# Will this change to a Trainium2 kernel pass its check?

The kernel runs 3 model parts in a row (loftr, wavlm, wan) on the 8 cores of one Trainium2 chip. It is written with Tile and Bass and kept as a source tree under src/, which a build step joins into one file. The check builds it, runs it in the instruction-level simulator with the race detector on, and compares the outputs with a reference. The source before the change passes.

## The change

~~~diff
--- a/src/common/attend.py
+++ b/src/common/attend.py
@@ -1,13 +1,14 @@
 from concourse import mybir
 from src.common import softmax
 BF16 = mybir.dt.bfloat16
-def weights(h, k, *, score, banks, p, pT, neg, total, turn_banks):
+def weights(h, k, *, score, banks, p, pT, neg, total, turn_banks, fill):
     nc, pe, act, dve = h.nc, h.pe, h.act, h.dve
     scored = []
     for b, bank in enumerate(banks):
         for i in range(2):
             ins = score(2 * b + i, bank[:, i * 256 : (i + 1) * 256])
         scored.append(pe.up(ins))
+    fill(3)
     done = {}
     exps = {}
     def maxima(b):
@@ -29,6 +30,8 @@
         view = bank[:, 0:384].bitcast(BF16)
         for i in range(3):
             pair = part * 3 + i
+            if pair in (2, 4):
+                fill(1)
             pe.wait(dve, ready[pair // 2])
             for rt in range(2):
                 at = (i * 2 + rt) * 128
--- a/src/schedule.py
+++ b/src/schedule.py
@@ -82,19 +82,18 @@
     wavlm.feed_forward(h, k, w)
     x.scatter(*((flat(w[f"w_parts{c}"]), flat(w[f"w_part{c}"])) for c in range(2)))
     y0.send(x, l["l_ynat"], w["w_parts1"][:, :, :, :])
-    wan.modulation(h, k, n, 1)
-    x.gather((n["n_modg1"][:, :].rearrange("p (r c) -> p r c", r=8), n["n_msend1"][:, :]))
     wan.rope_tables(h, k, n)
-    wan.keep_warm(h, k, 14)
-    with s.block(h, "stream_cq1", gate=w["w_parts1"]):
-        wan_loads.square(s, n, ins, "cq", range(1, 2))
+    wan.keep_warm(h, k, 8)
+    with s.block(h, "stream_cq3", gate=w["w_parts1"]):
+        wan_loads.square(s, n, ins, "cq", range(3, 4))
     wavlm.finish(h, k, w)
     wan.input_norm(h, k, n, w)
     x.gather((flat(n["n_ng"]), flat3(n["n_wn"])))
-    wan.spread_rest(h, n)
-    wan.keep_warm(h, k, 20)
-    with s.block(h, "stream_cq3", gate=n["n_ng"]):
-        wan_loads.square(s, n, ins, "cq", range(2, 4))
+    wan.modulation(h, k, n, 1)
+    x.gather((n["n_modg1"][:, :].rearrange("p (r c) -> p r c", r=8), n["n_msend1"][:, :]))
+    wan.keep_warm(h, k, 10)
+    with s.block(h, "stream_cq1", gate=n["n_ng"]):
+        wan_loads.square(s, n, ins, "cq", range(1, 3))
         wan_loads.square(s, n, ins, "o", range(0, 2))
     wan.queries_keys(h, k, n)
     x.gather((n["n_sg"][:, :], n["n_srow"][:, :]), pattern="R p f -> S (R p) f")
@@ -109,6 +108,7 @@
     wan.self_attention(h, k, n)
     x.scatter((flat(n["n_recv"]), flat(n["n_send"])))
     wan.keep_warm(h, k, 14)
+    wan.spread_rest(h, n)
     wan.zeros(h, n)
     wavlm.rows_out(h, k, w)
     with s.block(h, "stream_last", gate=n["n_recv"]):
--- a/src/wan/tokens.py
+++ b/src/wan/tokens.py
@@ -34,6 +34,7 @@
         h, banks=h.bank[2:4], w=quarters(t, "o"), x=mix, bias=t["n_bias"][:, 0, :], pick=k["pick64"],
         ready=[lambda: pe.wait(dve, mixB), lambda: None])
     pe.holds(*(t[f"n_wo{q}"] for q in range(4)), t["n_recv"], at=done[1])
+    filler(h, k, h.bank[5])(3)
     x2 = gated(h, t, banks=h.bank[2:4], done=done, gate=GATE1, base=lambda b: y, out="n_x2")
     counts = []
     for b in range(2):
@@ -56,6 +57,7 @@
             kk = 6 * b + i
             ins = nc.tensor.matmul(total, lhsT=k["ones"][:, :], rhs=t["n_sq"][:, kk, :], start=kk == 0, stop=kk == KT - 1)
     act.wait(pe, pe.up(ins))
+    filler(h, k, h.bank[0])(4)
     scale = norms.rsqrt(h, t["n_rs"][:, :], total, 1.0 / D, EPS, factor=math.log(SCALE))
     dve.wait(act, scale)
     rs = t["n_rs"][:, :].unsqueeze(1).unsqueeze(1).to_broadcast([128, 3, 2, N])
@@ -75,7 +77,8 @@
             )
         return ins
     done = attend.weights(
-        h, k, score=score, banks=h.bank[0:3], p=t["n_p2"], pT=t["n_pT2"], neg=t["n_neg"], total=t["n_tot"], turn_banks=h.bank[3:5]
+        h, k, score=score, banks=h.bank[0:3], p=t["n_p2"], pT=t["n_pT2"], neg=t["n_neg"], total=t["n_tot"], turn_banks=h.bank[3:5],
+        fill=filler(h, k, h.bank[7]),
     )
     for part in range(2):
         bank = h.bank[part]
--- a/src/wavlm/attend.py
+++ b/src/wavlm/attend.py
@@ -1,5 +1,6 @@
 from concourse import mybir
 from src.common import attend
+from src.common.warm import filler
 from src.wavlm.config import N
 BF16 = mybir.dt.bfloat16
 def window_attention(h, k, t):
@@ -12,6 +13,7 @@
         )
     done = attend.weights(
         h, k, score=score, banks=h.bank[0:3], p=t["w_p"], pT=t["w_pT"], neg=t["w_neg"], total=t["w_sum"], turn_banks=h.bank[3:5],
+        fill=filler(h, k, h.bank[7]),
     )
     for part in range(2):
         bank = h.bank[part]
--- a/src/wavlm/layer.py
+++ b/src/wavlm/layer.py
@@ -24,7 +24,7 @@
 def attention(h, k, t):
     with h.section("wavlm_attend"):
         attend.window_attention(h, k, t)
-        h.pe.holds(*_names(t, "kg", "qbd", "pos", "p", "vn", "pT"), k["ident"], k["flip"], *h.bank[0:5])
+        h.pe.holds(*_names(t, "kg", "qbd", "pos", "p", "vn", "pT"), k["ident"], k["flip"], *h.bank[0:5], h.bank[7])
         h.act.holds(*_names(t, "p", "pT", "neg", "sum", "mixT"), *h.bank[0:5])
         h.dve.holds(*_names(t, "p", "pT", "neg", "sum", "mixT"), *h.bank[0:5])
 def close_attention(h, k, t, src, view):
~~~

## Review

The change adds filler calls to src/common/attend.py, moves modulation and spread_rest in src/schedule.py, and reorders the cq loads. In what order does src/schedule.py issue sections, gathers and stream blocks, and which gates do they carry?

~~~text
$ cat -n src/schedule.py | sed -n '1,80p'
1	from src.common import consts
2	from src.common.arena import Arena, BF16
3	from src.common.exchange import ROWS, Exchange
4	from src.common.lanes import Hands, Lane
5	from src.common.root import Rows
6	from src.common.stream import Stream
7	from src.loftr import front as loftr_front
8	from src.loftr import layer as loftr
9	from src.loftr import plan as loftr_plan
10	from src.loftr.config import NA, NB
11	from src.wan import layer as wan
12	from src.wan import loads as wan_loads
13	from src.wan import plan as wan_plan
14	from src.wavlm import layer as wavlm
15	from src.wavlm import plan as wavlm_plan
16	from src.wavlm import qkv as wavlm_loads
17	from src.wavlm.exchange import window
18	def flat(t, pattern="p a b c -> p a (b c)"):
19	    return t[:, :, :, :].rearrange(pattern)
20	def flat3(t):
21	    return t[:, :, :].rearrange("p a b -> p (a b)")
22	def run(tc, ins, outs):
23	    nc = tc.nc
24	    arena = Arena(nc)
25	    h = Hands(tc)
26	    s = Stream(tc)
27	    x = Exchange(tc)
28	    s.small, s.rows, s.late, s.bias = (Lane(tc, None, n) for n in ("small", "rows", "late", "bias"))
29	    k = arena.plan(consts.ROWS)
30	    l, w, n = arena.plan(loftr_plan.ROWS), arena.plan(wavlm_plan.ROWS), arena.plan(wan_plan.ROWS)
31	    ins = {name: v[:] for name, v in ins.items()}
32	    ins["table"] = nc.inline_tensor(consts.table_data(), name="table_in")[:, :]
33	    ins["percore"] = nc.inline_tensor(consts.per_core_data().reshape(8 * 128, consts.PER_CORE), name="percore_in")[:, :]
34	    y0, y1 = Rows(nc, "y0_all", NA + NB, BF16), Rows(nc, "y1_all", NA, BF16)
35	    loftr.opening(h, s, k, l, ins)
36	    with s.block(h, "stream_loftr", small=[s.late, s.bias]):
37	        wan_loads.mem_rows(s, n, ins)
38	        wan_loads.cross_columns(s, n, ins)
39	        wan_loads.bias_rows(s.late, nc.sync, n, ins)
40	        for rows in (y0, y1):
41	            rows.clear(s.bias, nc.sync, k["zero"])
42	    wavlm.zeros(h, k, w)
43	    x.scatter((l["l_got"][:, :], l["l_send"][:, :]), pattern=ROWS)
44	    with s.block(h, "stream_loftr_o", gate=l["l_got"]):
45	        loftr_front.later_loads(s, l, ins, ("o",))
46	    loftr.queries(h, k, l)
47	    loftr.prefix(h, k, l)
48	    x.scatter((l["l_pab"][:, :], l["l_pre"][:, :]), pattern=ROWS)
49	    loftr.inside(h, k, l)
50	    wan.mem_columns(h, k, n)
51	    with s.block(h, "stream_wavlm", gate=l["l_pab"], small=[s.late, s.bias]):
52	        loftr_front.later_loads(s, l, ins, ("mup", "mdown"))
53	        wavlm_loads.bias_loads(s.bias, nc.sync, w, ins)
54	        wavlm_loads.loads(s, w, ins, ("k", "v", "q"))
55	        wavlm_loads.small_loads(h, s.late, nc.sync, k, w, ins)
56	        wan_loads.vector_rows(h, s.late, nc.sync, k["rows2"], ins)
57	    loftr.closing(h, k, l, n)
58	    loftr.feed_forward(h, k, l)
59	    wavlm.project(h, s, k, w, l["l_y"], l["l_y"][:, :, 0:NA])
60	    window(x, w)
61	    loftr.rows_out(h, k, l)
62	    wan.keep_warm(h, k, 16)
63	    with s.block(h, "stream_raw", gate=w["w_vn"]):
64	        wavlm_loads.loads(s, w, ins, ("o",))
65	        wan_loads.mod_columns(h, s, n, ins, 0)
66	        wavlm_loads.ffn_loads(s, w, ins)
67	        wan_loads.slot_columns(h, s, n, ins)
68	    wavlm.attention(h, k, w)
69	    wavlm.vector_table(h, k, w)
70	    wan.cond(h, k, n)
71	    wan.modulation(h, k, n, 0)
72	    x.gather((n["n_modg0"][:, :].rearrange("p (r c) -> p r c", r=8), n["n_msend0"][:, :]))
73	    wavlm.close_attention(h, k, w, l["l_y"], l["l_y"][:, :, 0:NA])
74	    x.gather(*((flat(w[f"w_xg{c}"]), flat3(w[f"w_nb{c}"])) for c in range(2)))
75	    wan.spread(h, k, n)
76	    wan.fold(h, n, range(0, 6))
77	    wan.keep_warm(h, k, 14)
78	    with s.block(h, "stream_mod", gate=w["w_xg1"], small=[s.late]):
79	        wan_loads.late_small(h, s.late, nc.sync, n, ins)
80	        wan_loads.mod_columns(h, s, n, ins, 1)
~~~

Lines 1 to 80 showed the arena plans, the streams and the order up to stream_mod, whose mod_columns part 1 load stands at line 80. In what order do the sections, gathers and stream blocks of lines 81 to 140 stand before the change?

~~~text
$ cat -n src/schedule.py | sed -n '80,145p'
80	        wan_loads.mod_columns(h, s, n, ins, 1)
81	        wan_loads.square(s, n, ins, "cq", range(0, 1))
82	    wavlm.feed_forward(h, k, w)
83	    x.scatter(*((flat(w[f"w_parts{c}"]), flat(w[f"w_part{c}"])) for c in range(2)))
84	    y0.send(x, l["l_ynat"], w["w_parts1"][:, :, :, :])
85	    wan.modulation(h, k, n, 1)
86	    x.gather((n["n_modg1"][:, :].rearrange("p (r c) -> p r c", r=8), n["n_msend1"][:, :]))
87	    wan.rope_tables(h, k, n)
88	    wan.keep_warm(h, k, 14)
89	    with s.block(h, "stream_cq1", gate=w["w_parts1"]):
90	        wan_loads.square(s, n, ins, "cq", range(1, 2))
91	    wavlm.finish(h, k, w)
92	    wan.input_norm(h, k, n, w)
93	    x.gather((flat(n["n_ng"]), flat3(n["n_wn"])))
94	    wan.spread_rest(h, n)
95	    wan.keep_warm(h, k, 20)
96	    with s.block(h, "stream_cq3", gate=n["n_ng"]):
97	        wan_loads.square(s, n, ins, "cq", range(2, 4))
98	        wan_loads.square(s, n, ins, "o", range(0, 2))
99	    wan.queries_keys(h, k, n)
100	    x.gather((n["n_sg"][:, :], n["n_srow"][:, :]), pattern="R p f -> S (R p) f")
101	    x.after(n["n_sg"][:, :])
102	    x.gather((n["n_kv2g"][:, :, :, :, :].rearrange("p r t a c -> p r (t a c)"), flat3(n["n_kvs2"][:, :, :, :].rearrange("p t a c -> p t (a c)"))),
103	             stream="quiet")
104	    wan.values_rope(h, k, n)
105	    wan.keep_warm(h, k, 6, bank=5)
106	    x.settle("quiet")
107	    with s.block(h, "stream_co", gate=n["n_sg"]):
108	        wan_loads.square(s, n, ins, "o", range(2, 4))
109	    wan.self_attention(h, k, n)
110	    x.scatter((flat(n["n_recv"]), flat(n["n_send"])))
111	    wan.keep_warm(h, k, 14)
112	    wan.zeros(h, n)
113	    wavlm.rows_out(h, k, w)
114	    with s.block(h, "stream_last", gate=n["n_recv"]):
115	        wan_loads.square(s, n, ins, "co", range(0, 4))
116	    wan.token_stages(h, k, n, w)
117	    with s.block(h, "stream_ffn"):
118	        wan_loads.feed_forward(s, n, ins)
119	    x.gather(*((flat(n[f"n_hg{c}"]), flat3(n[f"n_h3{c}"])) for c in range(4)))
120	    y1.send(x, w["w_ynat"], n["n_hg3"][:, :, :, :])
121	    gate = nc.sync.keepalive_nop([nc.sync.lower_ap(n["n_hg3"][:, :, :, :])])
122	    with tc.issue_after(gate.ins):
123	        y0.store(nc.sync, outs[0][0 : 8 * NA, :], 0, NA)
124	        y0.store(nc.sync, outs[0][8 * NA :, :], NA, NB)
125	        y1.store(nc.sync, outs[1][:, :])
126	    wan.keep_warm(h, k, 12)
127	    x.settle_all()
128	    wan.feed_forward(h, k, n)
129	    x.scatter(*((flat(n[f"n_parts{c}"]), flat(n[f"n_part{c}"])) for c in range(4)))
130	    wan.finish(h, k, n)
131	    yall = [n[f"n_yall{b}"] for b in range(2)]
132	    x.direct([y[:, :, :] for y in yall], lambda rank: [(y[:, rank, :], n[f"n_ynat{b}"][:, :]) for b, y in enumerate(yall)],
133	             lambda rank: [0], "root")
134	    x.settle_all()
135	    for b, y in enumerate(yall):
136	        dst = outs[2][:, b * 768 : b * 768 + 768].rearrange("(r p) f -> p r f", p=NA)
137	        (nc.sync, nc.scalar)[b].dma_start(out=dst, in_=y[:, :, :])
~~~

The schedule imports src/wan/layer.py as wan, which places modulation, keep_warm and spread_rest there. Which engines, banks, holds and tiles do these sections use, and what does each hold name?

~~~text
$ cat -n src/wan/layer.py | sed -n '1,80p'
1	from src.common import ffn
2	from src.common.lanes import GELU
3	from src.common.warm import warm
4	from src.wan import close, crosskv, mod, qkv, rope, selfatt, tokens
5	from src.wan.config import B_UP, KA, KB, KT, QA, QB, UP_ROWS, UP_TILES
6	def _names(t, *ns):
7	    return [t["n_" + n] for n in ns]
8	def cond(h, k, t):
9	    with h.section("wan_cond"):
10	        mod.silu(h, k, t)
11	        h.act.holds(t["n_mods"], k["vecs2"])
12	        h.dve.holds(*_names(t, "sc", "mods"), k["vecs2"])
13	def modulation(h, k, t, part):
14	    with h.section(f"wan_mod{part}"):
15	        mod.columns(h, k, t, h.bank[7], part)
16	        h.pe.holds(*_names(t, f"wmod{part}", "sc"), h.bank[7])
17	        h.dve.holds(t[f"n_msend{part}"], k["vecs2"], h.bank[7])
18	def keep_warm(h, k, count, bank=7):
19	    with h.section("warm"):
20	        warm(h, k, h.bank[bank], count)
21	        h.pe.holds(k["ident"], h.bank[bank])
22	def mem_columns(h, k, t):
23	    with h.section("wan_mem"):
24	        crosskv.turn_mem(h, k, t, h.bank[0:3])
25	        h.pe.holds(*_names(t, "mem", "memT"), k["ident"], *h.bank[0:3])
26	        h.act.holds(t["n_memT"], h.bank[1])
27	        h.dve.holds(t["n_memT"], h.bank[0], h.bank[2])
28	def spread(h, k, t):
29	    with h.section("wan_spread"):
30	        mod.slot_bias(h, k, t, h.bank[5], mod.spread(h, t, 0))
31	        h.pe.holds(*_names(t, "raw", "mod0"), h.bank[5])
32	        h.dve.holds(*_names(t, "mod0", "modg0", "mods", "bslot", "btmp"), k["vecs2"], k["percore"], h.bank[5])
33	def spread_rest(h, t):
34	    with h.section("wan_spread_rest"):
35	        mod.spread(h, t, 1)
36	        h.dve.holds(*_names(t, "modg1", "mods"))
37	def fold(h, t, rows):
38	    with h.section("wan_fold"):
39	        mod.fold(h, t, rows)
40	        h.act.holds(*_names(t, "raw", "mods", "junk32"))
41	        h.dve.holds(*_names(t, "raw", "mods", "wf", "junk32"))
42	def rope_tables(h, k, t):
43	    with h.section("wan_tables"):
44	        rope.tables(h, k, t, h.bank[4:6])
45	        h.pe.holds(t["n_dup"], k["ident"], *h.bank[4:6])
46	        h.act.holds(t["n_cs"], h.bank[5])
47	        h.dve.holds(*_names(t, "csn", "dup", "cs"), h.bank[4])
48	def input_norm(h, k, t, w):
49	    with h.section("wan_input"):
50	        close.input_norm(h, k, t, w, lambda i: None)
51	        h.pe.holds(w["w_y"], w["w_sq"], k["ones"], *h.bank[6:8])
52	        h.act.holds(w["w_c"], w["w_sq"], w["w_rs"], h.bank[7])
53	        h.dve.holds(w["w_y"], w["w_c"], w["w_rs"], t["n_wn"], *h.bank[6:8])
54	def queries_keys(h, k, t):
55	    with h.section("wan_qk"):
56	        qkv.project(h, k, t)
57	        h.pe.holds(*_names(t, "ng", "wf", "sqr"), k["cols"], *h.bank[0:6])
58	        h.act.holds(*_names(t, "sqr", "bslot"), *h.bank[0:6])
59	        h.dve.holds(*_names(t, "kq", "bslot"), k["vecs2"], *h.bank[0:6])
60	def values_rope(h, k, t):
61	    with h.section("wan_rope"):
62	        done = []
63	        for i, slot in enumerate((KA, KB, QA, QB)):
64	            done.append(rope.rotate(
65	                h, k, t, at=qkv.AT[slot], n=qkv.WIDTH[slot], bank=h.bank[i], buffer=i % 2, free=done[i - 2] if i > 1 else 0,
66	                table=512 if slot == QB else 0))
67	        qkv.values(h, t)
68	        h.pe.holds(*_names(t, "ng", "wf", "kq"), k["swap"], *h.bank[0:4], *h.bank[6:8])
69	        h.act.holds(t["n_v"], *h.bank[6:8])
70	        h.dve.holds(*_names(t, "v", "kq", "cs", "t1", "t2", "rot"), *h.bank[0:4], *h.bank[6:8])
71	def self_attention(h, k, t):
72	    with h.section("wan_selfatt"):
73	        keys, rq = selfatt.scales(h, k, t)
74	        selfatt.attention(h, k, t, keys, rq)
75	        h.pe.holds(*_names(t, "sg", "rot", "p", "v", "pT"), k["ones"], k["ident"], *h.bank)
76	        h.act.holds(*_names(t, "rk", "rq", "p", "neg", "tot", "pT", "send", "bslot"), *h.bank)
77	        h.dve.holds(*_names(t, "rk", "rq", "rot", "p", "neg", "tot", "pT", "send", "bslot"), k["percore"], *h.bank)
78	def zeros(h, t):
79	    with h.section("wan_zeros"):
80	        h.pool.up(h.nc.gpsimd.memset(t["n_q2p"][:, :, 1:3, :], 0.0))
~~~

The two reads of the schedule showed the old order: modulation 1 before rope_tables, spread_rest before queries_keys. Open hazards: placement of the cq tiles loaded in a new order, life of n_modg1 now read after self_attention, banks 0, 5 and 7 used by filler. The schedule showed four tile plans (consts, loftr, wavlm, wan) in one arena. What offsets does src/wan/plan.py give to the tiles the change touches, and which other tiles lie on the same bytes?

~~~text
$ cat -n src/wan/plan.py | sed -n '1,80p'
1	from src.common.arena import BF16, F32
2	ROWS = [
3	    ("n_wmod0", [128, 12, 384], BF16, "W1", 36864),
4	    ("n_wmod1", [128, 12, 768], BF16, "W1", 46080),
5	    *((f"n_wo{q}", [128, 3, 1536], BF16, "W1", 9216 * q) for q in range(4)),
6	    *((f"n_wcq{q}", [128, 3, 1536], BF16, "W1", 36864 + 9216 * q) for q in range(4)),
7	    *((f"n_wco{q}", [128, 3, 1536], BF16, "W2", 9216 * q) for q in range(4)),
8	    ("n_wup", [128, 12, 560], BF16, "W1", 0),
9	    ("n_wdown", [112, 5, 1536], BF16, "W1", 13440),
10	    *((f"n_hg{c}", [128, 8, 3, 64], BF16, "W1", 36864 + 3072 * c) for c in range(4)),
11	    *((f"n_part{c}", [128, 8, 3, 64], BF16, "W1", 49152 + 3072 * c) for c in range(4)),
12	    *((f"n_parts{c}", [128, 8, 3, 64], BF16, "W1", 61440 + 3072 * c) for c in range(4)),
13	    ("n_raw", [128, 12, 3, 256], BF16, "W1", 0),
14	    ("n_wckv", [128, 12, 384], BF16, "WM", 18432),
15	    ("n_wf", [128, 6, 6, 128], BF16, "WF", 0),
16	    ("n_mem", [128, 2, 1536], BF16, "W2", 36864),
17	    ("n_memT", [128, 12, 256], BF16, "W2", 27648),
18	    ("n_junk", [128, 1536], BF16, "AC", 33472),
19	    ("n_junk32", [128, 2, 3, 128], F32, "W2", 30720),
20	    ("n_kvs2", [128, 2, 2, 192], BF16, "WM", 12288),
21	    ("n_kv2g", [128, 8, 2, 2, 192], BF16, "WM", 0),
22	    ("n_k2T", [128, 12, 256], BF16, "WM", 12288),
23	    ("n_modg0", [128, 24], F32, "CK", 15456),
24	    ("n_modg1", [128, 48], F32, "CK", 15552),
25	    ("n_mods", [128, 72], F32, "CK", 15744),
26	    ("n_sc", [128, 12], BF16, "CK", 16032),
27	    ("n_mod0", [128, 12], BF16, "CK", 16064),
28	    ("n_bslot", [128, 8], F32, "CK", 16096),
29	    ("n_btmp", [128, 6], F32, "CK", 16320),
30	    ("n_msend0", [128, 3], F32, "CK", 16160),
31	    ("n_msend1", [128, 6], F32, "CK", 16192),
32	    ("n_gg", [128, 12], F32, "CK", 16224),
33	    ("n_r2", [128, 2], F32, "CK", 16288),
34	    ("n_bias", [12, 4, 128], BF16, "CK", 7264),
35	    ("n_bckv", [1, 384], BF16, "CK", 5152),
36	    ("n_wn", [128, 6, 64], BF16, "AC", 29888),
37	    ("n_ng", [128, 8, 6, 64], BF16, "W2", 18432),
38	    ("n_csn", [128, 12, 64], BF16, "W1", 64512),
39	    ("n_dup", [128, 12, 128], BF16, "W2", 24576),
40	    ("n_cs", [128, 2, 768], BF16, "WM", 24576),
41	    ("n_kq", [128, 1792], BF16, "AC", 0),
42	    ("n_rot", [128, 1792], BF16, "AC", 3584),
43	    ("n_sqr", [128, 2, 512], BF16, "AC", 7168),
44	    ("n_t1", [128, 2, 512], BF16, "AC", 9216),
45	    ("n_t2", [128, 2, 512], BF16, "AC", 33472),
46	    ("n_rk", [128, 512], F32, "AC", 11264),
47	    ("n_p", [128, 3, 512], BF16, "AC", 13312),
48	    ("n_v", [128, 4, 256], BF16, "AC", 16384),
49	    ("n_pT", [128, 4, 768], BF16, "WM", 18432),
50	    ("n_srow", [1, 1024], BF16, "AC", 25280),
51	    ("n_sg", [8, 1024], BF16, "AC", 31424),
52	    ("n_neg", [128, 6], F32, "AC", 23296),
53	    ("n_tot", [128, 6], F32, "AC", 23328),
54	    ("n_rq", [128, 6], F32, "AC", 23360),
55	    ("n_send", [128, 8, 2, 64], BF16, "AC", 18432),
56	    ("n_recv", [128, 8, 2, 64], BF16, "AC", 20480),
57	    ("n_mixB", [128, 4, 64], BF16, "AC", 22784),
58	    ("n_x2", [128, 12, 64], F32, "W2", 36864),
59	    ("n_x2b", [128, 12, 64], BF16, "W2", 39936),
60	    ("n_x3", [128, 12, 64], F32, "W2", 41472),
61	    ("n_x3b", [128, 12, 64], BF16, "W2", 44544),
62	    ("n_q2p", [128, 6, 4, 64], BF16, "AC", 0),
63	    ("n_p2", [128, 6, 256], BF16, "AC", 3072),
64	    ("n_pT2", [128, 12, 128], BF16, "AC", 6144),
65	    ("n_cmix", [128, 12, 64], BF16, "AC", 9216),
66	    ("n_c", [128, 12, 64], F32, "AC", 10752),
67	    ("n_sq", [128, 12, 64], BF16, "AC", 13824),
68	    ("n_n", [128, 12, 64], BF16, "AC", 15360),
69	    *((f"n_h3{c}", [128, 3, 64], BF16, "AC", 16896 + 384 * c) for c in range(4)),
70	    ("n_rs", [128, 64], F32, "AC", 22528),
71	    ("n_hid", [112, 5, 512], BF16, "WM", 18432),
72	    ("n_y", [128, 12, 64], BF16, "AC", 0),
73	    ("n_ynat0", [64, 768], BF16, "AC", 3072),
74	    ("n_ynat1", [64, 768], BF16, "AC", 4608),
75	    ("n_yall0", [64, 8, 768], BF16, "WM", 0),
76	    ("n_yall1", [64, 8, 768], BF16, "AC", 6144),
77	]
~~~

plan.py put n_csn at W1 64512, the start of n_wcq3, and n_wmod1 over n_wcq1 and n_wcq2. Open hazards: early n_wcq3, later n_wmod1 and n_modg1 reads, fill banks. The schedule showed Hands and Lane from src/common/lanes.py, which carry the holds, up and wait calls. What does a section do at its start and end, and what does holds order?

~~~text
$ cat -n src/common/lanes.py | sed -n '1,80p'
1	from contextlib import contextmanager
2	LN_EXP, GELU = "natural_log_exp_and_others", "gelu_apprx_tanh_and_others"
3	class Lane:
4	    def __init__(self, tc, engine, name):
5	        self.e, self.sem, self.n, self.held = engine, tc.alloc_semaphore(name), 0, []
6	    def up(self, ins, by=1):
7	        ins.then_inc(self.sem, by)
8	        self.n += by
9	        return self.n
10	    def then(self, ins):
11	        self.wait(self, self.up(ins))
12	        return self.n
13	    def wait(self, lane, count):
14	        if count:
15	            self.e.wait_ge(lane.sem, count)
16	    def holds(self, *tensors, at=None):
17	        self.held.append((at, [t[:] for t in tensors]))
18	class Hands:
19	    def __init__(self, tc):
20	        self.tc, self.nc = tc, tc.nc
21	        nc = tc.nc
22	        self.pe, self.act, self.dve, self.pool = (
23	            Lane(tc, e, n) for e, n in ((nc.tensor, "pe"), (nc.scalar, "act"), (nc.vector, "dve"), (nc.gpsimd, "pool"))
24	        )
25	        self.sp = Lane(tc, nc.sync, "sp")
26	        self.lanes = [self.pe, self.act, self.dve, self.pool, self.sp]
27	        self._me = {}
28	        self.bank = [nc.alloc_psum_tensor(f"bank{i}", [128, 512]) for i in range(8)]
29	    def me(self, engine):
30	        key = str(engine.engine)
31	        if key not in self._me:
32	            self._me[key] = engine.partition_id()
33	        return self._me[key]
34	    def table(self, name):
35	        self.nc.scalar.preload_act_table_set(name)
36	    @contextmanager
37	    def section(self, name, extra=()):
38	        done = {}
39	        lanes = [*self.lanes, *extra]
40	        for lane in lanes:
41	            lane.n, lane.held = 0, []
42	        with self.tc.tile_critical(name=name, done=done):
43	            yield
44	            for lane in lanes:
45	                assert lane.n or not lane.held, f"{name}: {lane.sem} holds tensors but never counts"
46	                if lane.n:
47	                    done[(lane.sem, lane.n)] = []
48	                for at, tensors in lane.held:
49	                    done.setdefault((lane.sem, at or lane.n), []).extend(tensors)
~~~

The lane methods wait and up were the whole ordering seen within a section. The change imports filler from src/common/warm.py. What does the filler issue, into which part of the bank, with what start and stop flags, and what reads does it make?

~~~text
$ cat -n src/common/warm.py | sed -n '1,40p'
1	def warm(h, k, bank, count):
2	    rhs = k["ident"][:, :].unsqueeze(1).to_broadcast([128, 4, 128])
3	    for _ in range(count):
4	        ins = h.nc.tensor.matmul(bank[:, :], lhsT=k["ident"][:, :], rhs=rhs, start=True, stop=True)
5	    return h.pe.up(ins)
6	def filler(h, k, bank):
7	    def fill(count):
8	        if count:
9	            warm(h, k, bank, count)
10	    return fill
~~~

The change adds filler calls to src/wan/tokens.py and passes a filler to attend.weights there. Which banks are live where the change puts fillers on bank 5, bank 0 and bank 7?

~~~text
$ cat -n src/wan/tokens.py | sed -n '1,80p'
1	import math
2	from concourse import mybir
3	from src.common import attend, matmul, norms
4	from src.common.warm import filler
5	from src.wan.crosskv import pieces
6	from src.wan.config import D, EPS, GATE1, KT, N, SCALE, SCALE2, SHIFT2
7	ALU, ACT = mybir.AluOpType, mybir.ActivationFunctionType
8	def tiles(bank, n=N):
9	    return bank[:, 0 : 6 * n].rearrange("p (k n) -> p k n", n=n)
10	def quarters(t, name):
11	    return lambda k: t[f"n_w{name}{k // 3}"][:, k % 3, :]
12	def gated(h, t, *, banks, done, gate, base, out, at=0):
13	    nc, dve = h.nc, h.dve
14	    counts = []
15	    for b, bank in enumerate(banks):
16	        cols = slice(at + 6 * b, at + 6 * b + 6)
17	        dve.wait(h.pe, done[b])
18	        dve.then(nc.vector.tensor_tensor(
19	            t[out][:, cols, :], tiles(bank), t["n_mods"][:, gate + 6 * b : gate + 6 * b + 6].unsqueeze(2).to_broadcast([128, 6, N]), ALU.mult))
20	        counts.append(dve.up(nc.vector.tensor_tensor(t[out][:, cols, :], t[out][:, cols, :], base(b), ALU.add)))
21	    return counts
22	def halves(wait, counts):
23	    return [lambda c=c: wait(c) for c in counts]
24	def output(h, k, t, y, meanwhile):
25	    nc, pe, act, dve = h.nc, h.pe, h.act, h.dve
26	    recv = t["n_recv"]
27	    pairs = recv[:, :, :, :].rearrange("p (j e) a n -> p j e a n", e=2)
28	    mixB = dve.up(nc.vector.tensor_tensor(t["n_mixB"][:, :, :], pairs[:, :, 0, 1, :], pairs[:, :, 1, 1, :], ALU.add))
29	    meanwhile()
30	    def mix(head):
31	        j, i = divmod(head, 3)
32	        return t["n_mixB"][:, j, :] if i == 1 else recv[:, 2 * j + i // 2, 0, :]
33	    done = matmul.square(
34	        h, banks=h.bank[2:4], w=quarters(t, "o"), x=mix, bias=t["n_bias"][:, 0, :], pick=k["pick64"],
35	        ready=[lambda: pe.wait(dve, mixB), lambda: None])
36	    pe.holds(*(t[f"n_wo{q}"] for q in range(4)), t["n_recv"], at=done[1])
37	    x2 = gated(h, t, banks=h.bank[2:4], done=done, gate=GATE1, base=lambda b: y, out="n_x2")
38	    counts = []
39	    for b in range(2):
40	        act.wait(dve, x2[b])
41	        counts.append(act.up(nc.scalar.copy(t["n_x2b"][:, 6 * b : 6 * b + 6, :], t["n_x2"][:, 6 * b : 6 * b + 6, :])))
42	    return counts
43	def queries(h, k, t, x2b):
44	    nc, pe, act, dve = h.nc, h.pe, h.act, h.dve
45	    banks = h.bank[5:7]
46	    done = matmul.square(
47	        h, banks=banks, w=quarters(t, "cq"), x=t["n_x2b"], bias=t["n_bias"][:, 1, :], pick=k["pick64"],
48	        ready=halves(lambda c: pe.wait(act, c), x2b))
49	    pe.holds(*(t[f"n_wcq{q}"] for q in range(4)), at=done[1])
50	    total = h.bank[7][:, 0:N]
51	    for b, bank in enumerate(banks):
52	        act.wait(pe, done[b])
53	        sq = act.up(nc.scalar.activation(t["n_sq"][:, 6 * b : 6 * b + 6, :], tiles(bank), ACT.Square))
54	        pe.wait(act, sq)
55	        for i in range(6):
56	            kk = 6 * b + i
57	            ins = nc.tensor.matmul(total, lhsT=k["ones"][:, :], rhs=t["n_sq"][:, kk, :], start=kk == 0, stop=kk == KT - 1)
58	    act.wait(pe, pe.up(ins))
59	    scale = norms.rsqrt(h, t["n_rs"][:, :], total, 1.0 / D, EPS, factor=math.log(SCALE))
60	    dve.wait(act, scale)
61	    rs = t["n_rs"][:, :].unsqueeze(1).unsqueeze(1).to_broadcast([128, 3, 2, N])
62	    for b, bank in enumerate(banks):
63	        out = t["n_q2p"][:, 3 * b : 3 * b + 3, 0:4:3, :]
64	        ins = nc.vector.tensor_tensor(out, bank[:, 0:384].rearrange("p (a e n) -> p a e n", e=2, n=N), rs, ALU.mult)
65	    return dve.up(ins)
66	def cross(h, k, t, q):
67	    have = []
68	    nc, pe, act, dve = h.nc, h.pe, h.act, h.dve
69	    pe.wait(dve, q)
70	    def score(pair, out):
71	        for hh in range(2):
72	            ins = nc.tensor.matmul(
73	                out, lhsT=t["n_q2p"][:, pair, 2 * hh : 2 * hh + 2, :], rhs=t["n_k2T"][:, 2 * pair + hh, :],
74	                start=hh == 0, stop=hh == 1, skip_group_check=True,
75	            )
76	        return ins
77	    done = attend.weights(
78	        h, k, score=score, banks=h.bank[0:3], p=t["n_p2"], pT=t["n_pT2"], neg=t["n_neg"], total=t["n_tot"], turn_banks=h.bank[3:5]
79	    )
80	    for part in range(2):
~~~

tokens.py showed banks 2-3 and 5-7 in use around the places of its first two fills. Still open is spread for part 1 after self_attention; layer.py line 35 calls it from src/wan/mod.py. Which columns of n_mods does spread write for part 0 and part 1, and which does fold read?

~~~text
$ cat -n src/wan/mod.py | sed -n '1,75p'
1	from concourse import bass, mybir
2	from src.common.consts import HALF
3	from src.wan.config import B_MOD, B_SLOT, COND, GATE1, SCALE1, SCALE2, SHIFT1
4	ALU, ACT = mybir.AluOpType, mybir.ActivationFunctionType
5	def silu(h, k, t):
6	    nc, act, dve = h.nc, h.act, h.dve
7	    cond = k["vecs2"][:, COND : COND + 12]
8	    e = t["n_mods"][:, 0:12]
9	    act.wait(dve, dve.up(nc.vector.tensor_scalar(e, cond, -1.0, 80.0, ALU.mult, ALU.min)))
10	    dve.wait(act, act.up(nc.scalar.activation(e, e, ACT.Exp)))
11	    dve.then(nc.vector.tensor_scalar(e, e, 1.0, None, ALU.add))
12	    dve.then(nc.vector.reciprocal(e, e))
13	    return dve.up(nc.vector.tensor_tensor(t["n_sc"][:, :], e, cond, ALU.mult))
14	def columns(h, k, t, bank, part):
15	    nc, pe, dve = h.nc, h.pe, h.dve
16	    first, count = (0, 3) if part == 0 else (3, 6)
17	    for n in range(count):
18	        for kk in range(12):
19	            ins = nc.tensor.matmul(
20	                bank[:, n : n + 1], lhsT=t[f"n_wmod{part}"][:, kk, n * 128 : n * 128 + 128], rhs=t["n_sc"][:, kk : kk + 1],
21	                start=kk == 0, stop=kk == 11,
22	            )
23	    dve.wait(pe, pe.up(ins))
24	    b = k["vecs2"][:, B_MOD + first : B_MOD + first + count]
25	    dve.up(nc.vector.tensor_tensor(t[f"n_msend{part}"][:, :], bank[:, 0:count], b, ALU.add))
26	def spread(h, t, part):
27	    nc, dve = h.nc, h.dve
28	    g, m = t[f"n_modg{part}"], t["n_mods"]
29	    first = 0 if part == 0 else GATE1
30	    scale = SCALE1 if part == 0 else SCALE2
31	    if part == 0:
32	        nc.vector.tensor_copy(t["n_mod0"][:, :], g[:, SHIFT1 : SHIFT1 + 12])
33	    dve.then(nc.vector.tensor_copy(m[:, first : first + g.shape[1]], g[:, :]))
34	    return dve.up(nc.vector.tensor_scalar(m[:, scale : scale + 12], g[:, scale - first : scale - first + 12], 1.0, None, ALU.add))
35	def slot_bias(h, k, t, bank, ready):
36	    nc, pe, dve = h.nc, h.pe, h.dve
37	    pe.wait(dve, ready)
38	    for i in range(6):
39	        for kk in range(12):
40	            ins = nc.tensor.matmul(
41	                bank[:, i : i + 1], lhsT=t["n_raw"][:, kk, i // 2, (i % 2) * 128 : (i % 2) * 128 + 128],
42	                rhs=t["n_mod0"][:, kk : kk + 1], start=kk == 0, stop=kk == 11,
43	            )
44	    dve.wait(pe, pe.up(ins))
45	    pair = bank[:, 0:6].rearrange("p (a e) -> p a e", e=2)
46	    out = t["n_bslot"][:, 0:6].rearrange("p (a e) -> p a e", e=2)
47	    tmp = t["n_btmp"][:, 0:6].rearrange("p (a e) -> p a e", e=2)
48	    mask = [k["percore"][:, HALF + i : HALF + i + 1] for i in range(2)]
49	    for slot in range(2):
50	        ins = nc.vector.tensor_scalar(tmp[:, :, slot], pair[:, :, 0], mask[slot], None, ALU.mult)
51	    dve.then(ins)
52	    for slot in range(2):
53	        ins = nc.vector.scalar_tensor_tensor(out[:, :, slot], pair[:, :, 1], mask[1 - slot], tmp[:, :, slot], ALU.mult, ALU.add)
54	    dve.then(ins)
55	    return dve.up(nc.vector.tensor_tensor(t["n_bslot"][:, 0:6], t["n_bslot"][:, 0:6], k["vecs2"][:, B_SLOT : B_SLOT + 6], ALU.add))
56	def fold(h, t, rows):
57	    nc, act, dve = h.nc, h.act, h.dve
58	    wf = t["n_wf"][:, :, :, :].rearrange("p k (a e) c -> p k a e c", e=2)
59	    halves = [h.me(e) % 2 for e in (nc.scalar, nc.vector)]
60	    done = []
61	    for kk in rows:
62	        for slot in range(2):
63	            at = [x * 128 if slot == 0 else (1 - x) * 128 for x in halves]
64	            low = t["n_raw"][:, 6 + kk, :, bass.ds(at[0], 128)]
65	            top = t["n_raw"][:, kk, :, bass.ds(at[1], 128)]
66	            tmp = t["n_junk32"][:, slot, :, :]
67	            if len(done) > 1:
68	                act.wait(dve, done[-2])
69	            have = act.up(nc.scalar.activation(tmp, low, ACT.Copy, scale=t["n_mods"][:, SCALE1 + 6 + kk : SCALE1 + 7 + kk]))
70	            dve.wait(act, have)
71	            done.append(dve.up(nc.vector.scalar_tensor_tensor(
72	                wf[:, kk, :, slot, :], top, t["n_mods"][:, SCALE1 + kk : SCALE1 + kk + 1], tmp, ALU.mult, ALU.add)))
~~~

mod.py showed spread for part 1 writing n_mods from GATE1 on. Open: fill(3) on bank 5 in output stands before any wait on x2b. layer.py up to line 80 did not show what meanwhile runs, nor token_stages, named by src/schedule.py line 116. Which sequence of calls does it make, and which tiles and banks does each engine hold at its end?

~~~text
$ cat -n src/wan/layer.py | sed -n '78,125p'
78	def zeros(h, t):
79	    with h.section("wan_zeros"):
80	        h.pool.up(h.nc.gpsimd.memset(t["n_q2p"][:, :, 1:3, :], 0.0))
81	        h.pool.holds(t["n_q2p"])
82	def token_stages(h, k, t, w):
83	    with h.section("wan_tokens"):
84	        x2b = tokens.output(h, k, t, w["w_y"][:, :, :], lambda: crosskv.normal_keys(h, k, t))
85	        crosskv.turn_keys(h, k, t, [h.bank[i] for i in (0, 1, 4)])
86	        q = tokens.queries(h, k, t, x2b)
87	        cmix = tokens.cross(h, k, t, q)
88	        x3b = tokens.cross_output(h, k, t, cmix)
89	        tokens.second_norm(h, k, t, x3b)
90	        h.table(GELU)
91	        h.pe.holds(*_names(t, "mixB", "bias", "x2b", "sq", "q2p", "k2T", "p2", "pT2", "kv2g", "cmix", "wco0", "wco1", "wco2", "wco3", "x3b"))
92	        h.pe.holds(k["pick64"], k["ones"], k["ident"], *h.bank)
93	        h.act.holds(*_names(t, "x2", "x2b", "sq", "rs", "p2", "neg", "tot", "pT2", "cmix", "x3", "x3b", "c", "n", "mods", "kv2g", "junk", "r2", "gg", "k2T"), *h.bank)
94	        h.dve.holds(*_names(t, "mixB", "x2", "mods", "q2p", "rs", "neg", "tot", "p2", "pT2", "cmix", "x3", "c", "n", "kv2g", "gg", "r2", "k2T"), w["w_y"], k["vecs2"], *h.bank)
95	def feed_forward(h, k, t):
96	    with h.section("wan_ffn"):
97	        bias = k["vecs2"][:, B_UP : B_UP + 5]
98	        x = _names(t, *(f"hg{c}" for c in range(4)))
99	        have = ffn.up(h, x=x, w=t["n_wup"], bias=bias, hid=t["n_hid"], tiles=UP_TILES, rows=UP_ROWS, banks=h.bank)
100	        h.pool.wait(h.act, have[0])
101	        for b in range(2):
102	            ins = h.nc.gpsimd.memset(t[f"n_yall{b}"][:, :, :], 0.0)
103	        h.pool.up(ins)
104	        h.pool.holds(*_names(t, "yall0", "yall1"))
105	        part = _names(t, *(f"part{c}" for c in range(4)))
106	        ffn.down(h, hid=t["n_hid"], w=t["n_wdown"], part=part, tiles=UP_TILES, rows=UP_ROWS, banks=h.bank, have=have, reuse=UP_TILES)
107	        h.pe.holds(*x, *_names(t, "wup", "wdown", "hid"), *h.bank)
108	        h.act.holds(t["n_hid"], k["vecs2"], *h.bank)
109	        h.dve.holds(*h.bank)
110	def finish(h, k, t):
111	    with h.section("wan_finish"):
112	        close.finish(h, k, t)
113	        h.pe.holds(*_names(t, "parts0", "parts1", "parts2", "parts3", "bias", "y"), k["pick64"], k["ident"], *h.bank[0:4])
114	        h.act.holds(*_names(t, "x2", "y"), *h.bank[0:4])
115	        h.dve.holds(*_names(t, "x2", "x3", "mods"), *h.bank[0:4])
~~~

layer.py line 4 imports crosskv, whose normal_keys is called between the mixB add and the output matmuls, with turn_keys after output. Which banks does src/wan/crosskv.py write and read there, on which engines, and with what waits?

~~~text
$ cat -n src/wan/crosskv.py | sed -n '1,80p'
1	import math
2	from concourse import mybir
3	from src.common import norms
4	from src.wan.config import D, EPS, G_CK, G_CQ
5	ALU, ACT = mybir.AluOpType, mybir.ActivationFunctionType
6	BF16 = mybir.dt.bfloat16
7	def turn_mem(h, k, t, banks):
8	    nc, pe, act, dve = h.nc, h.pe, h.act, h.dve
9	    for b, bank in enumerate(banks):
10	        view = bank[:, :].bitcast(BF16)
11	        for i in range(4):
12	            for tt in range(2):
13	                at = i * 256 + tt * 128
14	                src = t["n_mem"][:, tt, (b * 4 + i) * 128 : (b * 4 + i) * 128 + 128]
15	                ins = nc.tensor.transpose(view[:, at : at + 128], src, k["ident"][:, :])
16	        turned = pe.up(ins)
17	        lane, copy = (act, nc.scalar.copy) if b % 2 else (dve, nc.vector.tensor_copy)
18	        lane.wait(pe, turned)
19	        have = lane.up(copy(t["n_memT"][:, b * 4 : b * 4 + 4, :], view.rearrange("p (k r) -> p k r", r=256)))
20	        pe.wait(lane, have)
21	def project(h, k, t, banks):
22	    nc, pe = h.nc, h.pe
23	    counts = []
24	    for tt, bank in enumerate(banks):
25	        out = bank[:, 0:384]
26	        nc.tensor.matmul(out, lhsT=k["ones"][0:1, :], rhs=t["n_bckv"][0:1, :], start=True, stop=False)
27	        for kk in range(12):
28	            ins = nc.tensor.matmul(out, lhsT=t["n_memT"][:, kk, tt * 128 : tt * 128 + 128], rhs=t["n_wckv"][:, kk, :], start=False, stop=kk == 11)
29	        counts.append(pe.up(ins))
30	    return counts
31	def store(h, t, banks, counts):
32	    nc, act, dve = h.nc, h.act, h.dve
33	    for tt, bank in enumerate(banks):
34	        lane, copy = (act, nc.scalar.copy) if tt else (dve, nc.vector.tensor_copy)
35	        lane.wait(h.pe, counts[tt])
36	        lane.holds(t["n_kvs2"], at=lane.up(copy(t["n_kvs2"][:, tt, :, :], bank[:, 0:384].rearrange("p (a c) -> p a c", a=2))))
37	def pieces(head):
38	    core, at = divmod(head * 128, 192)
39	    return [(core, at, 128, 0)] if at <= 64 else [(core, at, 64, 0), (core + 1, 0, 64, 64)]
40	def _rows(t, tt):
41	    return t["n_kv2g"][:, :, tt, 0, :]
42	def normal_keys(h, k, t):
43	    nc, act, dve = h.nc, h.act, h.dve
44	    vecs = k["vecs2"]
45	    nc.vector.tensor_tensor(t["n_gg"][:, :], vecs[:, G_CQ : G_CQ + 12], vecs[:, G_CK : G_CK + 12], ALU.mult)
46	    for tt in range(2):
47	        junk = t["n_junk"][:, :].rearrange("p (r c) -> p r c", r=8)
48	        act.then(nc.scalar.activation(junk, _rows(t, tt), ACT.Square, accum_out=t["n_r2"][:, tt : tt + 1]))
49	    dve.wait(act, norms.rsqrt(h, t["n_r2"][:, :], t["n_r2"][:, :], 1.0 / D, EPS))
50	    for tt in range(2):
51	        ins = nc.vector.tensor_scalar(_rows(t, tt), _rows(t, tt), t["n_r2"][:, tt : tt + 1], None, ALU.mult)
52	    dve.up(ins)
53	def turn_keys(h, k, t, banks):
54	    nc, pe, act, dve = h.nc, h.pe, h.act, h.dve
55	    pe.wait(dve, dve.n)
56	    act.wait(dve, dve.n)
57	    for b, bank in enumerate(banks):
58	        view = bank[:, :].bitcast(BF16)
59	        for i in range(4):
60	            head = b * 4 + i
61	            for tt in range(2):
62	                for core, c, width, row in pieces(head):
63	                    out = view[row : row + width, i * 256 + tt * 128 : i * 256 + tt * 128 + 128]
64	                    ins = nc.tensor.transpose(out, _rows(t, tt)[:, core, c : c + width], k["ident"][:, :])
65	        turned = pe.up(ins)
66	        lane = act if b % 2 else dve
67	        lane.wait(pe, turned)
68	        for i in range(4):
69	            head = b * 4 + i
70	            out, src, g = t["n_k2T"][:, head, :], view[:, i * 256 : i * 256 + 256], t["n_gg"][:, head : head + 1]
71	            if lane is act:
72	                ins = nc.scalar.activation(out, src, ACT.Copy, scale=g)
73	            else:
74	                ins = nc.vector.tensor_scalar(out, src, g, None, ALU.mult)
75	        lane.up(ins)
~~~

normal_keys touches no bank and output uses banks 2 and 3, so fill(3) on bank 5 finds no earlier reader inside the section. In turn_keys, DVE reads bank 0 at lines 69 to 75 and the tensor engine does not wait after it; fill(4) writes bank 0. Does matmul.square make the tensor engine wait for DVE in between?

~~~text
$ cat -n src/common/matmul.py | sed -n '1,70p'
1	from concourse import mybir
2	BF16 = mybir.dt.bfloat16
3	def bias_cols(nc, out, bias, pick, tiles, n, first=0):
4	    rows = bias.shape[0]
5	    return nc.tensor.matmul(
6	        out, lhsT=bias, rhs=pick[0:rows, first : first + tiles, 0:n], start=True, stop=False, skip_group_check=True
7	    )
8	def weight_cols(nc, bank, w, x, ks, tiles, n, first=0, wait=None, last=True):
9	    ins = None
10	    for t in range(tiles):
11	        for k in ks:
12	            if wait is not None:
13	                wait(t, k)
14	            ins = nc.tensor.matmul(
15	                bank[:, t * n : (t + 1) * n],
16	                lhsT=(w(k) if callable(w) else w[:, k, :])[:, (first + t) * 128 : (first + t + 1) * 128],
17	                rhs=x(k) if callable(x) else x[:, k, :],
18	                start=False,
19	                stop=last and k == ks[-1],
20	                skip_group_check=True,
21	            )
22	    return ins
23	def transposes(nc, outs, ins, identity):
24	    last = None
25	    for o, i in zip(outs, ins):
26	        last = nc.tensor.transpose(o, i, identity)
27	    return last
28	def token_rows(nc, banks, x, w, bias, ones, kt, n, width, wait=None):
29	    for i, bank in enumerate(banks):
30	        cols = slice(i * width, (i + 1) * width)
31	        out = bank[0:n, 0:width]
32	        nc.tensor.matmul(out, lhsT=ones[0:1, 0:n], rhs=bias[0:1, cols], start=True, stop=False)
33	        for k in range(kt):
34	            if wait is not None:
35	                wait(i, k)
36	            ins = nc.tensor.matmul(out, lhsT=x[:, k, 0:n], rhs=w[:, k, cols], start=False, stop=k == kt - 1)
37	    return ins
38	def square(h, *, banks, w, x, bias, pick, ready, n=64):
39	    counts = []
40	    for b, bank in enumerate(banks):
41	        bias_cols(h.nc, bank[:, 0 : 6 * n], bias, pick, 6, n, first=6 * b)
42	    for half in range(2):
43	        ready[half]()
44	        for b, bank in enumerate(banks):
45	            ins = weight_cols(h.nc, bank, w, x, range(6 * half, 6 * half + 6), 6, n, first=6 * b, last=half == 1)
46	            if half:
47	                counts.append(h.pe.up(ins))
48	    return counts
~~~

matmul.square waits only through ready, which for queries is the ACT counts x2b, so no PE wait on DVE was seen between the bank 0 reads of turn_keys and fill(4). tokens.py line 59 puts norms.rsqrt right after the place of fill(4). On which engines does rsqrt run, and does it make the tensor engine wait?

~~~text
$ cat -n src/common/norms.py | sed -n '1,60p'
1	from concourse import mybir
2	ALU = mybir.AluOpType
3	ACT = mybir.ActivationFunctionType
4	def over_tiles(ap, kt):
5	    return ap.unsqueeze(1).to_broadcast([ap.shape[0], kt, ap.shape[-1]])
6	def center_and_scale(h, *, x, xb, ready, ones, banks, c, sq, rs, out, kt, n, eps, fill=lambda n: None, gaps=(3, 5)):
7	    nc, pe, act, dve = h.nc, h.pe, h.act, h.dve
8	    d = float(kt * 128)
9	    b0, b1 = (b[:, 0:n] for b in banks)
10	    for k in range(kt):
11	        ready(k)
12	        ins = nc.tensor.matmul(b0, lhsT=ones, rhs=xb[:, k, :], start=k == 0, stop=k == kt - 1)
13	    summed = pe.up(ins)
14	    fill(gaps[0])
15	    dve.wait(pe, summed)
16	    centred = dve.up(nc.vector.scalar_tensor_tensor(c, over_tiles(b0, kt), -1.0 / d, x, ALU.mult, ALU.add))
17	    act.wait(dve, centred)
18	    squared = act.up(nc.scalar.activation(sq, c, ACT.Square))
19	    pe.wait(act, squared)
20	    for k in range(kt):
21	        ins = nc.tensor.matmul(b1, lhsT=ones, rhs=sq[:, k, :], start=k == 0, stop=k == kt - 1)
22	    act.wait(pe, pe.up(ins))
23	    fill(gaps[1])
24	    scale = rsqrt(h, rs, b1, 1.0 / d, eps)
25	    dve.wait(act, scale)
26	    return dve.up(nc.vector.tensor_tensor(out, c, over_tiles(rs, kt), ALU.mult))
27	def rsqrt(h, out, x, scale, eps, factor=0.0):
28	    h.act.then(h.nc.scalar.activation(out, x, ACT.Ln, bias=eps, scale=scale))
29	    return h.act.up(h.nc.scalar.activation(out, out, ACT.Exp, bias=factor, scale=-0.5))
30	def gain_and_bias(h, *, x, out, gain, bias, kt, chunks=()):
31	    nc, act, dve = h.nc, h.act, h.dve
32	    have = dve.n
33	    act.wait(dve, have)
34	    dve.wait(dve, have)
35	    for k in range(kt):
36	        dst = chunks[k // 3][:, k % 3, :] if chunks else out[:, k, :]
37	        g, b = gain[:, k : k + 1], bias[:, k : k + 1]
38	        if k % 3 == 2:
39	            act.up(nc.scalar.activation(dst, x[:, k, :], ACT.Identity, bias=b, scale=g))
40	        else:
41	            ins = nc.vector.tensor_scalar(dst, x[:, k, :], g, b, ALU.mult, ALU.add)
42	        if k % 3 == 1:
43	            dve.up(ins)
44	        if chunks and k % 3 == 2:
45	            dve.holds(chunks[k // 3], at=dve.n)
46	            act.holds(chunks[k // 3], at=act.n)
47	    return [(dve, dve.n), (act, act.n)]
~~~

norms.rsqrt runs on ACT only. n_csn is held by DVE in wan_tables, issued ahead of the early n_wcq3 load. One hazard fires on the lines read: bank 0 in wan_tokens. Left open: the scheduler's order. Does the check report bank 0?

## Verdict

1. The change delays modulation 1 and spread_rest, loads n_wcq3 early and adds fillers.
2. n_wcq3 shares W1 64512 with n_csn. DVE holds n_csn in wan_tables (layer.py 47), issued ahead of stream_cq3, so the load likely waits. n_wcq1 and n_wcq2 still follow modulation 1, which holds n_wmod1.
3. spread_rest writes n_mods from GATE1 on (mod.py 29-34); the read at tokens.py 37, in token_stages, comes later.
4. In wan_tokens, fill(3) on bank 5 follows normal_keys, which touches no bank. Bank 7 in cross follows the wait on q, hence rsqrt.
5. fill(4) in queries writes bank 0. turn_keys gets banks 0, 1 and 4 (layer.py 85); DVE copies bank 0 into n_k2T (crosskv.py 66-75). Afterwards the tensor engine waits on ACT: x2b, counted before turn_keys, and sq, whose ACT chain waits on the tensor engine. No DVE wait lies between. Before, pe.wait(dve, q) at tokens.py 69 guarded the first rewrite of bank 0; the filler stands ahead of it.
6. The lane methods wait and up are the whole ordering seen within a section, so the detector should report unordered bank 0 accesses.

Forecast: data race.

## The check

~~~text
tile_stack_loftr_wavlm_wan.py: 40 modules, 2064 lines
E   concourse.bass_interp.WorkerRaceCondition: Worker process crashed during simulation: 1 (exit code 1), 2 (exit code 1), 3 (exit code 1), 4 (exit code 1), 5 (exit code 1), 6 (exit code 1), 7 (exit code 1), 8 (exit code 1)
E   Worker 1 raised bass_rust.PsumBankConflict: PSUM bank conflict (core 0): PE WRITE(bank0) and the earlier DVE READ(bank0) both use PSUM bank 0, partitions 0-31, and nothing orders them: the earlier instruction is DVE instruction #170 and engine PE is only synchronized with DVE instructions through #166. Two engines may not access one 2048-byte PSUM bank within the same 32-partition quadrant at the same time, reads included and whether or not their bytes overlap (here partitions 0-127 on DVE and 0-127 on PE): the bank is one single-ported RAM per partition and the hardware does not arbitrate. On trn2 the NEFF runs to completion and NRT reports TRAINIUM_NC_ERROR_TYPE_PSUM_COLLISION (NRT_EXEC_COMPLETED_WITH_ERR, code 1004), a colliding read can return corrupted data and a colliding Activation or DVE write is mostly dropped; measured for every pairing of a PE write, an Activation read or write and a DVE read or write in one block, clean across quadrants and across banks. Order the two with a semaphore wait, or put them on different banks. (neuron-cc's scheduler fences such pairs, in a
E   Prior Instruction I-4493 : DVE TensorScalarPtr out=[dt.bfloat16@timed_kernel/n_k2T_221_set+768:[[3072, 128], [1, 256]]] in=[dt.bfloat16@bank0_set+768:[[1024, 128], [1, 256]], dt.float32@timed_kernel/n_gg_231_set+3:[[12, 128], [1, 1]]] op0=AluOpType.mult reverse0=False op1=AluOpType.bypass reverse1=False apply_transpose=False is_tensor_scalar_addr=False is_scalar_tensor_tensor=False is_tensor_tensor_scan=False negate_second_output=False  update:S[dve]++1 layer=timed_kernel
E   Current Instruction I-4693 :  PE Matmult out=[dt.float32@bank0_set:[[512, 128], [1, 512]]] in=[dt.bfloat16@timed_kernel/ident_94_set:[[128, 128], [0, 4], [1, 128]], dt.bfloat16@timed_kernel/ident_94_set:[[128, 128], [1, 128]]] start_tensor_calc=True stop_tensor_calc=True tile_size=(128, 128) tile_position=(0, 0)  layer=timed_kernel
E   Prior READ AP: PhysicalAccessPattern(ap=[[1024, 128], [1, 256]], offset=768, dtype=dt.bfloat16, dynamic_ap_info=None, memref='bank0', memsetref='bank0_set', shape_register=None, bass_ap=None)
E   Current WRITE AP: PhysicalAccessPattern(ap=[[512, 128], [1, 512]], offset=0, dtype=dt.float32, dynamic_ap_info=None, memref='bank0', memsetref='bank0_set', shape_register=None, bass_ap=None)
E   Prior Instruction Traceback:
E     File "test_sim_stack_loftr_wavlm_wan.py", line 1161, in test_tile_stack_loftr_wavlm_wan
E       _rtest()
E     File "test_sim_stack_loftr_wavlm_wan.py", line 867, in test_tile_stack_loftr_wavlm_wan
E       _ret = tile_stack_loftr_wavlm_wan_kernel(tc, ins, outs)
E     File "src/main.py:17, in tile_stack_loftr_wavlm_wan_kernel
E       schedule__run(tc, ins, outs)
E     File "src/schedule.py:116, in schedule__run
E       wan_layer__token_stages(h, k, n, w)
E     File "src/wan/layer.py:85, in wan_layer__token_stages
E       wan_crosskv__turn_keys(h, k, t, [h.bank[i] for i in (0, 1, 4)])
E     File "src/wan/crosskv.py:74, in wan_crosskv__turn_keys
E       ins = nc.vector.tensor_scalar(out, src, g, None, wan_crosskv__ALU.mult)
E   Current Instruction Traceback:
E     File "test_sim_stack_loftr_wavlm_wan.py", line 1161, in test_tile_stack_loftr_wavlm_wan
E       _rtest()
E     File "test_sim_stack_loftr_wavlm_wan.py", line 867, in test_tile_stack_loftr_wavlm_wan
E       _ret = tile_stack_loftr_wavlm_wan_kernel(tc, ins, outs)
E     File "src/main.py:17, in tile_stack_loftr_wavlm_wan_kernel
E       schedule__run(tc, ins, outs)
E     File "src/schedule.py:116, in schedule__run
E       wan_layer__token_stages(h, k, n, w)
E     File "src/wan/layer.py:86, in wan_layer__token_stages
E       q = wan_tokens__queries(h, k, t, x2b)
E     File "src/wan/tokens.py:60, in wan_tokens__queries
E       common_warm__filler(h, k, h.bank[0])(4)
E     File "src/common/warm.py:9, in fill
E       common_warm__warm(h, k, bank, count)
E     File "src/common/warm.py:4, in common_warm__warm
E       ins = h.nc.tensor.matmul(bank[:, :], lhsT=k["ident"][:, :], rhs=rhs, start=True, stop=True)
E   (The other workers' errors are in this exception's `raised`, and on stderr.)
1 failed
~~~

## Finding the cause

The run answered the open question with a conflict on bank 0: the crosskv.py line 74 read is DVE instruction 170, and PE at tokens.py line 60 is synchronized through 166. This patch moves the filler to bank 2. Does the check accept bank 2, whose reads in gated precede the awaited x2b counts?

PsumBankConflict names the PE write of bank 0 at src/wan/tokens.py line 60 (fill(4), added by the change) and the earlier DVE read of bank 0 at src/wan/crosskv.py line 74. turn_keys uses bank 0 first, and DVE scales it into n_k2T. After that, PE waits in queries for the ACT counts x2b, issued before turn_keys, and sq; the ACT work behind sq waits for PE, not for that DVE read. So PE is synchronized through DVE instruction 166 while the read is 170. The wait on q at the head of cross comes after the filler. Bank 2 is ready earlier: DVE reads it in gated, ACT waits for that before x2b, and PE waits for x2b before the filler.

~~~diff
--- a/src/wan/tokens.py
+++ b/src/wan/tokens.py
@@ -57,7 +57,7 @@
             kk = 6 * b + i
             ins = nc.tensor.matmul(total, lhsT=k["ones"][:, :], rhs=t["n_sq"][:, kk, :], start=kk == 0, stop=kk == KT - 1)
     act.wait(pe, pe.up(ins))
-    filler(h, k, h.bank[0])(4)
+    filler(h, k, h.bank[2])(4)
     scale = norms.rsqrt(h, t["n_rs"][:, :], total, 1.0 / D, EPS, factor=math.log(SCALE))
     dve.wait(act, scale)
     rs = t["n_rs"][:, :].unsqueeze(1).unsqueeze(1).to_broadcast([128, 3, 2, N])
~~~

The check likely passes: the filler on bank 2 is ordered after the DVE reads in gated through x2b, and the next user of bank 2, the scores of cross, runs on the same engine.

~~~text
tile_stack_loftr_wavlm_wan.py: 40 modules, 2064 lines
Relative error of output 0 in the simulator: 3.018e-03
Relative error of output 1 in the simulator: 8.437e-03
Relative error of output 2 in the simulator: 8.076e-03
1 passed
~~~

## Why

In src/wan/tokens.py the change put fill(4) on bank 0 inside queries. turn_keys in src/wan/crosskv.py had handed bank 0 to DVE, which scales it into n_k2T at line 74. Between those transposes and the filler, PE waits for ACT counts: x2b, counted before turn_keys, and sq, behind which ACT waits for PE and not for that DVE read. The first run raised PsumBankConflict on this pair: DVE instruction 170 against a PE synchronized through 166. Moving only this filler to bank 2, with all else in the change kept, passed, which isolates its use of bank 0 as what failed.

In these runs, a PE rewrite of bank 0 after turn_keys failed ahead of pe.wait(dve, q), while bank 0 held where its first such rewrite came behind that wait, in cross.

Read before the verdict: src/schedule.py:1-80, src/schedule.py:80-145, src/wan/layer.py:1-80, src/wan/plan.py:1-80, src/common/lanes.py:1-80, src/common/warm.py:1-40, src/wan/tokens.py:1-80, src/wan/mod.py:1-75, src/wan/layer.py:78-125, src/wan/crosskv.py:1-80, src/common/matmul.py:1-70, src/common/norms.py:1-60.
